# Will this change to a Trainium2 kernel pass its check?

The kernel runs 3 model parts in a row (pythia, phi, minicpm) on the 8 cores of one Trainium2 chip. It is written with Tile and Bass and kept as a source tree under src/, which a build step joins into one file. The check builds it, runs it in the instruction-level simulator with the race detector on, and compares the outputs with a reference. The source before the change passes.

## The change

~~~diff
--- a/src/common/base.py
+++ b/src/common/base.py
@@ -11,7 +11,7 @@
 GROUPS = [list(range(N_CORES))]
 ALL_CORES = ("core_a", "core_b", "hbm")
 STAGES = (
-    "pythia.head", "pythia.attention", "pythia.up", "pythia.down", "phi.up", "phi.qkv", "phi.down",
+    "pythia.head", "pythia.attention", "pythia.up", "pythia.down", "phi.up", "phi.norm", "phi.qk", "phi.v", "phi.down",
     "minicpm.queries", "minicpm.attention", "minicpm.mix", "minicpm.ffn",
 )
 
--- a/src/minicpm/plan.py
+++ b/src/minicpm/plan.py
@@ -3,8 +3,8 @@
 from src.minicpm.config import (
     B, BL, C, CORES, D, FL, H, HE, HL, HQ, KT_D, KT_F, KV, NB, NL, REM, ROT, ROW, ROW_END, ST, WD_CHUNKS, WG_CHUNKS, WQ_CHUNKS,
 )
-GIVEN, EARLY, FRONT, ATTENTION, MIX, FFN = (
-    "phi.qkv", "phi.down", "minicpm.queries", "minicpm.attention", "minicpm.mix", "minicpm.ffn",
+GIVEN, EARLY, CACHE, FRONT, ATTENTION, MIX, FFN = (
+    "phi.qk", "phi.v", "phi.down", "minicpm.queries", "minicpm.attention", "minicpm.mix", "minicpm.ffn",
 )
 def pairs(**shapes):
     return {k: v for name, shape in shapes.items() for k, v in each(name, [shape] * 2).items()}
@@ -13,7 +13,8 @@
     hold(EARLY, MIX, xs=[B, NL]),
     hold(EARLY, FRONT, gat=[P, KT_D], rows=[1, ROW_END], wkv=[P, KT_D, KV], wuk=[P, 2, HL * HE]),
     hold(EARLY, FRONT, **by_cut("wq", WQ_CHUNKS, lambda n: [P, n * HL * HQ + 32])),
-    hold(EARLY, ATTENTION, **each("rot", [[P, 32, ROT]] * 2), **each("lat", [[P, ST, C]] * BL)),
+    hold(EARLY, ATTENTION, rot0=[P, 32, ROT], lat0=[P, ST, C]),
+    hold(CACHE, ATTENTION, rot1=[P, 32, ROT], **{f"lat{i}": [P, ST, C] for i in range(1, BL)}),
     hold(FRONT, MIX, wuv=[P, 2, H, HE], wo=[P, 4, 5, NL]),
     hold(FRONT, FFN, **by_cut("wg", WG_CHUNKS, lambda n: [P, 2, n, FL])),
     hold(FRONT, FRONT, rope=[P, ROT]),
--- a/src/phi/plan.py
+++ b/src/phi/plan.py
@@ -3,37 +3,41 @@
 from src.phi.config import (
     CHUNKS, CW, D, DC, E, EARLY_CUTS, FIRST_CUTS, FL, HEAD, HL, JT, KC, KD, KS, NL, ROT, ROWS, SENDS, T, TT, UP_CUTS,
 )
-FIRST, EARLY, UP, QKV, DOWN = "pythia.up", "pythia.down", "phi.up", "phi.qkv", "phi.down"
+FIRST, EARLY, UP, NORM, QK, V, DOWN = "pythia.up", "pythia.down", "phi.up", "phi.norm", "phi.qk", "phi.v", "phi.down"
 TAIL, STORED = "minicpm.queries", "minicpm.attention"
 def w_up(n0, n1):
     return dict(list(by_cut("wup", UP_CUTS, lambda n: [P, n, FL]).items())[n0:n1])
 PLAN = [
     hold(FIRST, UP, **w_up(0, FIRST_CUTS)),
-    hold(EARLY, UP, x=[P, TT, D], gain_bias=[2 * KS, DC], biases=[1, len(ROWS), NL], **w_up(FIRST_CUTS, EARLY_CUTS)),
+    hold(EARLY, EARLY, gain_bias=[2 * KS, DC]),
+    hold(EARLY, UP, x=[P, TT, D], biases=[1, len(ROWS), NL], **w_up(FIRST_CUTS, EARLY_CUTS)),
     hold(EARLY, UP, cos=[P, TT, ROT], sin=[P, TT, ROT], bup=[P, JT]),
     hold(EARLY, UP, F32, stats=[P, TT, KS * 6], eps=[P, 1]),
-    hold(EARLY, QKV, F32, mask=[P, P]),
-    hold(UP, UP, **w_up(EARLY_CUTS, len(UP_CUTS))),
-    hold(EARLY, UP, xg0=[P, KC, TT, P + 2]),
-    hold(EARLY, UP, F32, gbf=[P, KD, 2]),
-    hold(UP, UP, xg1=[P, KD - KC, TT, P + 2], bout=[P, 2, NL], parts0=[P, 2, TT], parts1=[P, 2, TT]),
-    hold(UP, UP, F32, mv=[P, TT, 2], s32=[P, 2, TT], scaled=[P, KC, T]),
-    hold(UP, UP, F32, 2, shifts=[P, KC, T]),
-    hold(UP, QKV, hT=[P, KD, T], bqkv=[P, 3, NL], **each("wqk", [[P, 2, KC, NL]] * KS)),
-    hold(UP, QKV, F32, cos2=[P, TT, 2, ROT], sin2=[P, TT, 2, ROT]),
-    hold(UP, QKV, **each("wv", [[P, KC, NL]] * KS)),
-    hold(UP, QKV, F32, spread=[P, 2, T], saved=[P, JT, TT, P + 2], bupf=[P, JT], up_bias=[P, JT]),
+    hold(EARLY, NORM, xg0=[P, KC, TT, P + 2]),
+    hold(EARLY, NORM, F32, gbf=[P, KD, 2]),
+    hold(EARLY, V, F32, mask=[P, P]),
+    hold(UP, UP, bout=[P, 2, NL], parts0=[P, 2, TT], parts1=[P, 2, TT]),
+    hold(UP, UP, F32, mv=[P, TT, 2], s32=[P, 2, TT]),
+    hold(UP, NORM, xg1=[P, KD - KC, TT, P + 2], **w_up(EARLY_CUTS, len(UP_CUTS))),
+    hold(NORM, NORM, F32, scaled=[P, KC, T]),
+    hold(NORM, NORM, F32, 2, shifts=[P, KC, T]),
+    hold(UP, V, F32, cos2=[P, TT, 2, ROT], sin2=[P, TT, 2, ROT], spread=[P, 2, T], bupf=[P, JT]),
+    hold(UP, V, bqkv=[P, 3, NL]),
     hold(UP, DOWN, xres=[P, TT, NL]),
     hold(UP, DOWN, F32, bsum=[P, NL]),
-    hold(QKV, QKV, qk=[P, TT, 2 * HL, E], qkT=[E, 2 * HL, T]),
-    hold(QKV, QKV, F32, qk_full=[P, 2, NL], rot_a=[P, 2 * HL, 2 * ROT], rot_b=[P, 2 * HL, 2 * ROT]),
-    hold(QKV, QKV, F32, neg=[P, TT, HL]),
-    hold(QKV, DOWN, F32, sums=[P, TT, HL]),
-    hold(QKV, DOWN, p0=[P, HL, P], p1=[P, HL, T], v=[P, TT, NL], hid=[P, JT, T], **each("wo", [[P, D]] * 3)),
-    hold(QKV, DOWN, **each("wdown", [[P, D]] * JT)),
-    hold(QKV, DOWN, recv0=[P, N_CORES, CHUNKS, CW]),
-    hold(QKV, TAIL, recv1=[P, N_CORES, CHUNKS, CW]),
-    hold(QKV, STORED, rows_out0=[P, D], rows_out1=[P, D]),
+    hold(UP, QK, **each("wqk", [[P, 2, KC, NL]] * KS)),
+    hold(UP, V, **each("wv", [[P, KC, NL]] * KS)),
+    hold(NORM, V, F32, saved=[P, JT, TT, P + 2]),
+    hold(NORM, V, hT=[P, KD, T]),
+    hold(NORM, DOWN, **each("wdown", [[P, D]] * JT), **each("wo", [[P, D]] * 3)),
+    hold(QK, V, qk=[P, TT, 2 * HL, E], qkT=[E, 2 * HL, T]),
+    hold(QK, V, F32, qk_full=[P, 2, NL], rot_a=[P, 2 * HL, 2 * ROT], rot_b=[P, 2 * HL, 2 * ROT]),
+    hold(QK, V, F32, neg=[P, TT, HL], up_bias=[P, JT]),
+    hold(QK, DOWN, F32, sums=[P, TT, HL]),
+    hold(QK, DOWN, p0=[P, HL, P], p1=[P, HL, T], v=[P, TT, NL], hid=[P, JT, T]),
+    hold(QK, DOWN, recv0=[P, N_CORES, CHUNKS, CW]),
+    hold(QK, TAIL, recv1=[P, N_CORES, CHUNKS, CW]),
+    hold(QK, STORED, rows_out0=[P, D], rows_out1=[P, D]),
     hold(DOWN, DOWN, pT=[P, HL, 3 * P], mix=[P, TT, 3 * P], mixT0=[P, 3, P], mixT1=[P, 3, P]),
     hold(DOWN, DOWN, partial0=[P, N_CORES, CHUNKS, CW], head=[HEAD, NL]),
     hold(DOWN, DOWN, **{f"partial1{c0}": [P, N_CORES, c1 - c0, CW] for c0, c1 in SENDS}),
@@ -43,7 +47,9 @@
     banks(EARLY, EARLY, gains=5),
     banks(EARLY, UP, turned=(6, 7)),
     banks(UP, UP, up=(0, 1, 2, 3, 4, 5), spread=7),
-    banks(QKV, QKV, qk=(6, 0), qk_turned=(2, 5), scores=(6, 5, 0, 1), v=(3, 4)),
+    banks(QK, QK, qk=(6, 0)),
+    banks(QK, V, qk_turned=(2, 5), scores=(6, 5, 0, 1)),
+    banks(V, V, v=(3, 4)),
     banks(DOWN, DOWN, p_turned=(6, 0), mix=(1, 6), mix_turned=(0, 1)),
     banks(DOWN, DOWN, partial0=(7, 2, 5, 3, 4), partial1=(0, 6, 1, 7, 2, 5)),
 ]
--- a/src/phi/qkv.py
+++ b/src/phi/qkv.py
@@ -3,7 +3,6 @@
 from src.common.pe import product
 from src.phi.attention import exponentiate, row_max, scores, transpose_qk
 from src.phi.config import HL, KC, KD, NL, P, ROT, TT
-from src.phi.loads import down_loads, out_loads
 from src.phi.up import finish_up
 def project_qk(env, tt, *chunks):
     if 0 in chunks:
@@ -26,9 +25,8 @@
     src, out, n = full[:].rearrange("p i (h e) -> p (i h) e", h=HL), env.qk[:, tt, :, :], 2 * ROT
     rotate(env.dve, out[:, :, 0:n], src[:, :, 0:n], env.cos2[:, tt], env.sin2[:, tt], (env.rot_a, env.rot_b))
     copy(env.act, out[:, :, n:], src[:, :, n:])
-def run(env):
+def run_qk(env):
     env.qk_acc, env.v_acc, env.s = ([None] * TT for _ in range(3))
-    env.stream.run("phi_down_loads", down_loads(env))
     project_qk(env, 0, 0, 1, 2, 3)
     project_qk(env, 1, 0)
     project_qk(env, 0, 4)
@@ -43,7 +41,7 @@
         row_max(env, 0, pair)
         exponentiate(env, 0, pair)
     project_qk(env, 1, 4)
-    env.stream.run("phi_out_loads", out_loads(env))
+def run_v(env):
     finish_qk(env, 1)
     project_v(env, 0, 0, 18)
     transpose_qk(env, 1)
--- a/src/phi/up.py
+++ b/src/phi/up.py
@@ -3,7 +3,7 @@
 from src.common.heads import angle_tables
 from src.common.vectors import rows_to_all, sum_of_biases
 from src.phi.attention import mask_constant
-from src.phi.config import JT, KD, P, TT, UP_CUTS
+from src.phi.config import EARLY_CUTS, JT, KD, P, TT, UP_CUTS
 from src.phi.loads import qkv_loads, residual_loads
 from src.phi.norm import (
     constants, copy_gain_bias, finish_stats, normalize, rstd, scale_x, shift, spread_gain_bias, spread_stats, turn_x, xg,
@@ -87,15 +87,16 @@
     up(10, 12)
     spread_stats(env)
     env.pool.tensor_copy(out=env.bupf[:], in_=env.bup[:])
-    up(12, 14)
+    up(12, UP_CUTS[EARLY_CUTS][0])
+    beside.end()
+def run_norm(env):
     normalize(env, 0, 4)
     normalize(env, 4, 8)
-    up(14, 16)
+    project_up(env, 14, 16)
     normalize(env, 8, 12)
-    up(16, 18)
+    project_up(env, 16, 18)
     normalize(env, 12, 16)
     normalize(env, 16, 20)
-    up(18, 20, by_feature=True)
+    project_up(env, 18, 20, by_feature=True)
     save_up(env)
-    beside.end()
 
--- a/src/schedule.py
+++ b/src/schedule.py
@@ -57,13 +57,18 @@
     enter("phi.up")
     stores, sums, rows = pythia_down.tail(one)
     phi_up.run(two, Beside({0: [stores], 3: [sums], 8: [rows]}))
-    enter("phi.qkv")
+    enter("phi.norm")
+    stream.run("phi_down_loads", phi_loads.down_loads(two) + phi_loads.out_loads(two))
+    phi_up.run_norm(two)
+    enter("phi.qk")
     buffers = phi_exchanges.buffers(two) + minicpm_exchanges.buffers(three)
     exchange.open(Block(phi_exchanges.NAMES + minicpm_exchanges.NAMES, [t[:] for t in buffers], sent=0))
-    phi_qkv.run(two)
-    enter("phi.down")
+    phi_qkv.run_qk(two)
+    enter("phi.v")
     minicpm_queries.query_padding(three)
     stream.run("minicpm_early_loads", minicpm_loads.early_loads(three))
+    phi_qkv.run_v(two)
+    enter("phi.down")
     return phi_down.run(two, lambda rows: hand_to_minicpm(two, three, rows))
 def hand_to_minicpm(two, three, rows):
     arrived = hand_over(two, "next", three.x[:], rows.unsqueeze(1), own=(two.pool, three.xs[:].unsqueeze(1)))
~~~

## Review

The change cuts phi.norm from the end of phi.up, splits phi.qkv into phi.qk and phi.v, and moves loads and tiles between them. First question: which files and lines in src/ name the stages and the hold and banks helpers?

~~~text
$ grep -rnE 'STAGES|def hold|def banks|def enter|enter\(|phi\.qkv|QKV\b|GIVEN|EARLY_CUTS|FIRST_CUTS' src
src/schedule.py:40:    enter("pythia.head")
src/schedule.py:42:    enter("pythia.attention")
src/schedule.py:44:    enter("pythia.up")
src/schedule.py:47:    enter("pythia.down")
src/schedule.py:57:    enter("phi.up")
src/schedule.py:60:    enter("phi.qkv")
src/schedule.py:64:    enter("phi.down")
src/schedule.py:73:    enter("minicpm.queries")
src/schedule.py:79:    enter("minicpm.attention")
src/schedule.py:81:    enter("minicpm.mix")
src/schedule.py:83:    enter("minicpm.ffn")
src/common/base.py:13:STAGES = (
src/common/base.py:14:    "pythia.head", "pythia.attention", "pythia.up", "pythia.down", "phi.up", "phi.qkv", "phi.down",
src/common/arena.py:2:from src.common.base import BF16, F32, P, STAGES
src/common/arena.py:10:        self.name, self.first, self.last = name, STAGES.index(first), STAGES.index(last)
src/common/arena.py:14:        assert self.first <= stage <= self.last, f"{name} has no place in {STAGES[stage]}"
src/common/arena.py:40:def hold(first, last, /, dtype=BF16, bufs=1, **shapes):
src/common/arena.py:42:def banks(first, last, /, **numbers):
src/common/arena.py:78:    def enter(self, stage):
src/common/arena.py:79:        assert STAGES.index(stage) >= self.stage, f"{stage} is over"
src/common/arena.py:80:        self.stage = STAGES.index(stage)
src/common/arena.py:109:        needs = [sum(s.size for s in slots if s.first <= i <= s.last) for i in range(len(STAGES))]
src/common/arena.py:110:        return ", ".join(f"{stage} {n}" for stage, n in zip(STAGES, needs))
src/common/consts.py:3:from src.common.base import F32, P, STAGES
src/common/consts.py:4:FIRST, LAST = STAGES[0], STAGES[-1]
src/phi/config.py:10:FIRST_CUTS = 6
src/phi/config.py:11:EARLY_CUTS = 9
src/phi/plan.py:4:    CHUNKS, CW, D, DC, E, EARLY_CUTS, FIRST_CUTS, FL, HEAD, HL, JT, KC, KD, KS, NL, ROT, ROWS, SENDS, T, TT, UP_CUTS,
src/phi/plan.py:6:FIRST, EARLY, UP, QKV, DOWN = "pythia.up", "pythia.down", "phi.up", "phi.qkv", "phi.down"
src/phi/plan.py:11:    hold(FIRST, UP, **w_up(0, FIRST_CUTS)),
src/phi/plan.py:12:    hold(EARLY, UP, x=[P, TT, D], gain_bias=[2 * KS, DC], biases=[1, len(ROWS), NL], **w_up(FIRST_CUTS, EARLY_CUTS)),
src/phi/plan.py:15:    hold(EARLY, QKV, F32, mask=[P, P]),
src/phi/plan.py:16:    hold(UP, UP, **w_up(EARLY_CUTS, len(UP_CUTS))),
src/phi/plan.py:22:    hold(UP, QKV, hT=[P, KD, T], bqkv=[P, 3, NL], **each("wqk", [[P, 2, KC, NL]] * KS)),
src/phi/plan.py:23:    hold(UP, QKV, F32, cos2=[P, TT, 2, ROT], sin2=[P, TT, 2, ROT]),
src/phi/plan.py:24:    hold(UP, QKV, **each("wv", [[P, KC, NL]] * KS)),
src/phi/plan.py:25:    hold(UP, QKV, F32, spread=[P, 2, T], saved=[P, JT, TT, P + 2], bupf=[P, JT], up_bias=[P, JT]),
src/phi/plan.py:28:    hold(QKV, QKV, qk=[P, TT, 2 * HL, E], qkT=[E, 2 * HL, T]),
src/phi/plan.py:29:    hold(QKV, QKV, F32, qk_full=[P, 2, NL], rot_a=[P, 2 * HL, 2 * ROT], rot_b=[P, 2 * HL, 2 * ROT]),
src/phi/plan.py:30:    hold(QKV, QKV, F32, neg=[P, TT, HL]),
(57 lines in all)
~~~

The grep pointed to src/common/arena.py lines 10 to 110 for placement and to src/phi/plan.py for the lifetimes. How does the arena place slots, check stage access, and split PSUM banks?

~~~text
$ cat -n src/common/arena.py | sed -n '1,80p'
1	from math import prod
2	from src.common.base import BF16, F32, P, STAGES
3	SBUF_BYTES = 212832
4	ALIGN = 32
5	N_BANKS = 8
6	BANK = 2048
7	SIZE = {BF16: 2}
8	class Stay:
9	    def __init__(self, name, first, last):
10	        self.name, self.first, self.last = name, STAGES.index(first), STAGES.index(last)
11	    def meets(self, other):
12	        return self.first <= other.last and other.first <= self.last
13	    def check(self, name, stage):
14	        assert self.first <= stage <= self.last, f"{name} has no place in {STAGES[stage]}"
15	class Slot(Stay):
16	    def __init__(self, name, shape, dtype, first, last, bufs):
17	        super().__init__(name, first, last)
18	        self.shape, self.dtype, self.bufs = shape, dtype, bufs
19	        self.offset, self.made, self.tile = 0, 0, None
20	    @property
21	    def step(self):
22	        return -(-prod(self.shape[1:]) * SIZE.get(self.dtype, 4) // ALIGN) * ALIGN
23	    @property
24	    def size(self):
25	        return self.step * self.bufs
26	    @property
27	    def end(self):
28	        return self.offset + self.size
29	class Banks(Stay):
30	    def __init__(self, name, first, last, numbers):
31	        super().__init__(name, first, last)
32	        self.numbers, self.taken = numbers if isinstance(numbers, tuple) else (numbers,), 0
33	        assert all(0 <= n < N_BANKS for n in self.numbers), name
34	    def next(self):
35	        self.taken += 1
36	        return self.numbers[(self.taken - 1) % len(self.numbers)]
37	    def of(self, i):
38	        self.taken += 1
39	        return self.numbers[i]
40	def hold(first, last, /, dtype=BF16, bufs=1, **shapes):
41	    return [Slot(name, shape, dtype, first, last, bufs) for name, shape in shapes.items()]
42	def banks(first, last, /, **numbers):
43	    return [Banks(name, first, last, n) for name, n in numbers.items()]
44	def each(name, shapes):
45	    return {f"{name}{i}": shape for i, shape in enumerate(shapes)}
46	def by_cut(name, cuts, shape):
47	    return each(name, (shape(k1 - k0) for k0, k1 in cuts))
48	def find_cut(cuts, k):
49	    return next((i, k - k0) for i, (k0, k1) in enumerate(cuts) if k0 <= k < k1)
50	def pack_in_order(slots):
51	    placed = []
52	    for slot in slots:
53	        slot.offset = 0
54	        for other in sorted((o for o in placed if o.meets(slot)), key=lambda o: o.offset):
55	            if slot.end > other.offset:
56	                slot.offset = max(slot.offset, other.end)
57	        placed.append(slot)
58	    return max(s.end for s in placed)
59	def pack(slots, tries=400):
60	    order = sorted(slots, key=lambda s: (-s.size, s.first, s.name))
61	    for _ in range(tries):
62	        size = pack_in_order(order)
63	        if size <= SBUF_BYTES:
64	            break
65	        order.sort(key=lambda s: s.end <= SBUF_BYTES)
66	    return size
67	class Arena:
68	    def __init__(self, stack, tc, plans):
69	        stays = [(f"{layer}.{s.name}", s) for layer, plan in plans.items() for part in plan for s in part]
70	        self.slots = {name: s for name, s in stays if isinstance(s, Slot)}
71	        self.banks = {name: s for name, s in stays if isinstance(s, Banks)}
72	        assert len(self.slots) + len(self.banks) == len(stays), "a plan has a name twice"
73	        size = pack(self.slots.values())
74	        assert size <= SBUF_BYTES, f"the plan needs {size} bytes: {self.usage()}"
75	        self.sbuf = stack.enter_context(tc.sbuf_pool(name="arena", bufs=1))
76	        self.psum = stack.enter_context(tc.psum_pool(name="banks", bufs=1))
77	        self.stage = 0
78	    def enter(self, stage):
79	        assert STAGES.index(stage) >= self.stage, f"{stage} is over"
80	        self.stage = STAGES.index(stage)
~~~

The remaining lines of src/common/arena.py, from 80, hold the tile requests and the sums named at lines 109 and 110. What do they check, and what is reported when the packing fails?

~~~text
$ cat -n src/common/arena.py | sed -n '80,150p'
80	        self.stage = STAGES.index(stage)
81	    def make(self, name):
82	        s = self.slots[name]
83	        s.check(name, self.stage)
84	        offset = s.offset + s.made % s.bufs * s.step
85	        s.made += 1
86	        return self.sbuf.tile(s.shape, s.dtype, name=name.replace(".", "_"), offset=offset)
87	    def tile(self, name):
88	        s = self.slots.get(name)
89	        if s is None:
90	            assert name + "0" in self.slots, f"no plan has {name}"
91	            return [self.tile(f"{name}{i}") for i in range(len(self.slots)) if f"{name}{i}" in self.slots]
92	        if s.tile is None:
93	            s.tile = self.make(name)
94	        s.check(name, self.stage)
95	        return s.tile
96	    def which(self, name):
97	        self.banks[name].check(name, self.stage)
98	        return self.banks[name]
99	    def bank(self, name, shape, dtype=F32):
100	        offset = self.which(name).next() * BANK
101	        return self.psum.tile(shape, dtype, name=name.replace(".", "_"), offset=offset)
102	    def every_bank(self, name):
103	        return [self.psum.tile([P, BANK // 4], F32, name=f"{name}_bank{n}", offset=n * BANK) for n in range(N_BANKS)]
104	    def finish(self):
105	        idle = [name for name, s in self.slots.items() if not s.made] + [n for n, b in self.banks.items() if not b.taken]
106	        assert not idle, f"nobody asks for {idle}"
107	    def usage(self):
108	        slots = self.slots.values()
109	        needs = [sum(s.size for s in slots if s.first <= i <= s.last) for i in range(len(STAGES))]
110	        return ", ".join(f"{stage} {n}" for stage, n in zip(STAGES, needs))
~~~

The arena places all slots by stage interval and checks stage at each tile request; the build asserts when a tile is asked outside it. The import in src/phi/up.py names src/phi/norm.py. Which tiles do normalize, scale_x, shift, rstd, spread_stats and copy_gain_bias request?

~~~text
$ cat -n src/phi/norm.py | sed -n '1,80p'
1	from src.common.base import ALU, BF16
2	from src.common.evacuate import add, copy, multiply, scale_slices, split
3	from src.common.norm import chunk_stats, inverse_deviation, mean_and_variance
4	from src.common.pe import product, transpose
5	from src.common.vectors import columns_by_slice
6	from src.phi.config import DC, EPS, KC, KS, P, T, TT
7	def constants(env):
8	    env.dve.memset(env.eps[:], EPS)
9	def spread_gain_bias(env):
10	    acc = env.bank("gains", [P, KC, 2 * KS])
11	    columns_by_slice(env, acc, env.gain_bias[:], KC)
12	    src = acc[:].rearrange("p i (v c) -> p c i v", v=2)
13	    copy(env.act, env.gbf[:].rearrange("p (c i) v -> p c i v", c=KS), src)
14	    copy(env.act, env.xg0[:, :, 0, P:], src[:, 0])
15	def copy_gain_bias(env):
16	    copy(env.pool, env.xg1[:, :, 0, P:], env.gbf[:, KC:, :])
17	def xg(env, k0, k1):
18	    return env.xg0[:, k0:k1] if k0 < KC else env.xg1[:, k0 - KC : k1 - KC]
19	def turn_x(env, c):
20	    env.turned = env.bank("turned", [P, KC, TT, P], BF16)
21	    for i in range(KC):
22	        for tt in range(TT):
23	            src = env.x[:, tt, c * DC : (c + 1) * DC].rearrange("t (p k) -> t k p", k=KC)[:, i, :]
24	            transpose(env, [(env.turned[:, i, tt, :], src)])
25	def scale_x(env, c):
26	    ks = range(c * KC, (c + 1) * KC)
27	    outs = [xg(env, k, k + 1)[:, 0, :, 0:P] for k in ks]
28	    scale_slices([env.act], outs, [env.turned[:, i] for i in range(KC)], [env.gbf[:, k, 0:1] for k in ks])
29	def norm_stats(env, tt):
30	    chunk_stats(env, env.stats[:, tt, :], [env.x[:, tt, c * DC : (c + 1) * DC] for c in range(KS)])
31	def finish_stats(env):
32	    mv, s = env.mv, env.s32
33	    for tt in range(TT):
34	        mean_and_variance(env, mv[:, tt, :], env.stats[:, tt, :])
35	    inverse_deviation(env, s[:, 0, :], mv[:, :, 1], env.eps[:])
36	    env.dve.scalar_tensor_tensor(out=s[:, 1, :], in0=mv[:, :, 0], scalar=-1.0, in1=s[:, 0, :], op0=ALU.mult, op1=ALU.mult)
37	    split(env, env.parts[0][:], env.parts[1][:], s[:])
38	def spread_stats(env):
39	    acc = env.bank("spread", [P, 2, T])
40	    for v in range(2):
41	        for tt in range(TT):
42	            for i, part in enumerate(env.parts):
43	                column = part[:, v, tt : tt + 1].to_broadcast([P, P])
44	                product(env, acc[:, v, tt * P : (tt + 1) * P], column, env.ident[:], i, 2)
45	    copy(env.dve, env.spread[:], acc[:])
46	def rstd(env):
47	    return env.spread[:, 0, :].rearrange("p (t c) -> p t c", t=TT)
48	def shift(env):
49	    return env.spread[:, 1, :].rearrange("p (t c) -> p t c", t=TT)
50	def normalize(env, k0, k1):
51	    n = k1 - k0
52	    shifts, scaled = env.fresh("shifts"), env.scaled
53	    gains, biases = ([env.gbf[:, k, v : v + 1] for k in range(k0, k1)] for v in range(2))
54	    scale_slices([env.act], [shifts[:, i, :] for i in range(n)], [env.spread[:, 1, :]] * n, gains, biases)
55	    out = scaled[:, 0:n, :].rearrange("p n (t c) -> p n t c", t=TT)
56	    multiply(env.dve, out, xg(env, k0, k1)[:, :, :, 0:P], rstd(env).unsqueeze(1).to_broadcast([P, n, TT, P]))
57	    add(env.dve, env.hT[:, k0:k1, :], scaled[:, 0:n, :], shifts[:, 0:n, :])
~~~

The lifetime lines of src/phi/plan.py that the change leaves in place have not been shown in full. What do the whole plan and its banks look like before the change?

~~~text
$ cat -n src/phi/plan.py | sed -n '1,60p'
1	from src.common.arena import banks, by_cut, each, hold
2	from src.common.base import F32, N_CORES, P
3	from src.phi.config import (
4	    CHUNKS, CW, D, DC, E, EARLY_CUTS, FIRST_CUTS, FL, HEAD, HL, JT, KC, KD, KS, NL, ROT, ROWS, SENDS, T, TT, UP_CUTS,
5	)
6	FIRST, EARLY, UP, QKV, DOWN = "pythia.up", "pythia.down", "phi.up", "phi.qkv", "phi.down"
7	TAIL, STORED = "minicpm.queries", "minicpm.attention"
8	def w_up(n0, n1):
9	    return dict(list(by_cut("wup", UP_CUTS, lambda n: [P, n, FL]).items())[n0:n1])
10	PLAN = [
11	    hold(FIRST, UP, **w_up(0, FIRST_CUTS)),
12	    hold(EARLY, UP, x=[P, TT, D], gain_bias=[2 * KS, DC], biases=[1, len(ROWS), NL], **w_up(FIRST_CUTS, EARLY_CUTS)),
13	    hold(EARLY, UP, cos=[P, TT, ROT], sin=[P, TT, ROT], bup=[P, JT]),
14	    hold(EARLY, UP, F32, stats=[P, TT, KS * 6], eps=[P, 1]),
15	    hold(EARLY, QKV, F32, mask=[P, P]),
16	    hold(UP, UP, **w_up(EARLY_CUTS, len(UP_CUTS))),
17	    hold(EARLY, UP, xg0=[P, KC, TT, P + 2]),
18	    hold(EARLY, UP, F32, gbf=[P, KD, 2]),
19	    hold(UP, UP, xg1=[P, KD - KC, TT, P + 2], bout=[P, 2, NL], parts0=[P, 2, TT], parts1=[P, 2, TT]),
20	    hold(UP, UP, F32, mv=[P, TT, 2], s32=[P, 2, TT], scaled=[P, KC, T]),
21	    hold(UP, UP, F32, 2, shifts=[P, KC, T]),
22	    hold(UP, QKV, hT=[P, KD, T], bqkv=[P, 3, NL], **each("wqk", [[P, 2, KC, NL]] * KS)),
23	    hold(UP, QKV, F32, cos2=[P, TT, 2, ROT], sin2=[P, TT, 2, ROT]),
24	    hold(UP, QKV, **each("wv", [[P, KC, NL]] * KS)),
25	    hold(UP, QKV, F32, spread=[P, 2, T], saved=[P, JT, TT, P + 2], bupf=[P, JT], up_bias=[P, JT]),
26	    hold(UP, DOWN, xres=[P, TT, NL]),
27	    hold(UP, DOWN, F32, bsum=[P, NL]),
28	    hold(QKV, QKV, qk=[P, TT, 2 * HL, E], qkT=[E, 2 * HL, T]),
29	    hold(QKV, QKV, F32, qk_full=[P, 2, NL], rot_a=[P, 2 * HL, 2 * ROT], rot_b=[P, 2 * HL, 2 * ROT]),
30	    hold(QKV, QKV, F32, neg=[P, TT, HL]),
31	    hold(QKV, DOWN, F32, sums=[P, TT, HL]),
32	    hold(QKV, DOWN, p0=[P, HL, P], p1=[P, HL, T], v=[P, TT, NL], hid=[P, JT, T], **each("wo", [[P, D]] * 3)),
33	    hold(QKV, DOWN, **each("wdown", [[P, D]] * JT)),
34	    hold(QKV, DOWN, recv0=[P, N_CORES, CHUNKS, CW]),
35	    hold(QKV, TAIL, recv1=[P, N_CORES, CHUNKS, CW]),
36	    hold(QKV, STORED, rows_out0=[P, D], rows_out1=[P, D]),
37	    hold(DOWN, DOWN, pT=[P, HL, 3 * P], mix=[P, TT, 3 * P], mixT0=[P, 3, P], mixT1=[P, 3, P]),
38	    hold(DOWN, DOWN, partial0=[P, N_CORES, CHUNKS, CW], head=[HEAD, NL]),
39	    hold(DOWN, DOWN, **{f"partial1{c0}": [P, N_CORES, c1 - c0, CW] for c0, c1 in SENDS}),
40	    hold(DOWN, DOWN, F32, total0=[P, NL], two=[P, 2, NL], inverse=[P, TT, HL]),
41	    hold(DOWN, TAIL, F32, total1=[P, NL]),
42	    hold(DOWN, DOWN, four=[P, 4, NL]),
43	    banks(EARLY, EARLY, gains=5),
44	    banks(EARLY, UP, turned=(6, 7)),
45	    banks(UP, UP, up=(0, 1, 2, 3, 4, 5), spread=7),
46	    banks(QKV, QKV, qk=(6, 0), qk_turned=(2, 5), scores=(6, 5, 0, 1), v=(3, 4)),
47	    banks(DOWN, DOWN, p_turned=(6, 0), mix=(1, 6), mix_turned=(0, 1)),
48	    banks(DOWN, DOWN, partial0=(7, 2, 5, 3, 4), partial1=(0, 6, 1, 7, 2, 5)),
49	]
~~~

The diff shows src/phi/qkv.py only in part. Which tiles and banks does each half, run_qk and run_v, request, and where does finish_up run?

~~~text
$ cat -n src/phi/qkv.py | sed -n '1,75p'
1	from src.common.evacuate import add, copy
2	from src.common.heads import rotate
3	from src.common.pe import product
4	from src.phi.attention import exponentiate, row_max, scores, transpose_qk
5	from src.phi.config import HL, KC, KD, NL, P, ROT, TT
6	from src.phi.loads import down_loads, out_loads
7	from src.phi.up import finish_up
8	def project_qk(env, tt, *chunks):
9	    if 0 in chunks:
10	        env.qk_acc[tt] = env.bank("qk", [P, 2, 512])
11	    for c in chunks:
12	        for k in range(c * KC, (c + 1) * KC):
13	            for i in range(2):
14	                h = env.hT[:, k, tt * P : (tt + 1) * P]
15	                product(env, env.qk_acc[tt][:, i, :NL], h, env.wqk[c][:, i, k % KC, :], k, KD)
16	def project_v(env, tt, k0, k1):
17	    if k0 == 0:
18	        env.v_acc[tt] = env.bank("v", [P, NL])
19	    for k in range(k0, k1):
20	        product(env, env.v_acc[tt][:], env.hT[:, k, tt * P : (tt + 1) * P], env.wv[k // KC][:, k % KC, :], k, KD)
21	def finish_v(env, tt):
22	    add(env.dve, env.v[:, tt, :], env.v_acc[tt][:], env.bqkv[:, 2, :])
23	def finish_qk(env, tt):
24	    full = env.qk_full
25	    add(env.dve, full[:], env.qk_acc[tt][:, :, :NL], env.bqkv[:, 0:2, :])
26	    src, out, n = full[:].rearrange("p i (h e) -> p (i h) e", h=HL), env.qk[:, tt, :, :], 2 * ROT
27	    rotate(env.dve, out[:, :, 0:n], src[:, :, 0:n], env.cos2[:, tt], env.sin2[:, tt], (env.rot_a, env.rot_b))
28	    copy(env.act, out[:, :, n:], src[:, :, n:])
29	def run(env):
30	    env.qk_acc, env.v_acc, env.s = ([None] * TT for _ in range(3))
31	    env.stream.run("phi_down_loads", down_loads(env))
32	    project_qk(env, 0, 0, 1, 2, 3)
33	    project_qk(env, 1, 0)
34	    project_qk(env, 0, 4)
35	    finish_up(env, 0, 5)
36	    finish_qk(env, 0)
37	    finish_up(env, 5, 7)
38	    project_qk(env, 1, 1, 2)
39	    transpose_qk(env, 0)
40	    project_qk(env, 1, 3)
41	    scores(env, 0)
42	    for pair in range(2):
43	        row_max(env, 0, pair)
44	        exponentiate(env, 0, pair)
45	    project_qk(env, 1, 4)
46	    env.stream.run("phi_out_loads", out_loads(env))
47	    finish_qk(env, 1)
48	    project_v(env, 0, 0, 18)
49	    transpose_qk(env, 1)
50	    finish_up(env, 7, 10)
51	    project_v(env, 0, 18, 20)
52	    project_v(env, 1, 0, 4)
53	    scores(env, 1)
54	    for pair in range(2):
55	        row_max(env, 1, pair)
56	        exponentiate(env, 1, pair)
57	    finish_v(env, 0)
58	    project_v(env, 1, 4, 20)
59	    finish_v(env, 1)
~~~

The import in src/phi/qkv.py names src/phi/attention.py. Which tiles and banks do scores, row_max, exponentiate, transpose_qk and mask_constant use?

~~~text
$ cat -n src/phi/attention.py | sed -n '1,75p'
1	from src.common.base import BF16
2	from src.common.evacuate import add, copy
3	from src.common.heads import turn_heads
4	from src.common.pe import product, transpose
5	from src.common.softmax import causal_mask, divide_sums, exponentials, negated_max
6	from src.phi.config import E, HL, MASKED, NL, P, SCALE, TT
7	PAIRS = [slice(h, h + 2) for h in range(0, HL, 2)]
8	def mask_constant(env):
9	    causal_mask(env, env.mask[:], MASKED)
10	def transpose_qk(env, tt):
11	    turn_heads(env, "qk_turned", env.qkT[:, :, tt * P : (tt + 1) * P], env.qk[:, tt, :, :], env.dve)
12	def scores(env, tt):
13	    n = (tt + 1) * P
14	    env.s[tt] = [env.bank("scores", [P, 2, n]) for _ in PAIRS]
15	    for h in range(HL):
16	        env.pe.matmul(
17	            env.s[tt][h // 2][:, h % 2, :], env.qkT[:, h, tt * P : (tt + 1) * P], env.qkT[:, HL + h, 0:n], start=True,
18	            stop=True,
19	        )
20	def row_max(env, tt, pair):
21	    s, diagonal = env.s[tt][pair], slice(tt * P, (tt + 1) * P)
22	    add(env.dve, s[:, :, diagonal], s[:, :, diagonal], env.mask[:].unsqueeze(1).to_broadcast([P, 2, P]))
23	    negated_max(env, env.neg[:, tt, PAIRS[pair]], s[:], SCALE)
24	def exponentiate(env, tt, pair):
25	    for i in range(2):
26	        h = PAIRS[pair].start + i
27	        exponentials(
28	            env, env.p[tt][:, h, :], env.s[tt][pair][:, i, :], SCALE, env.neg[:, tt, h : h + 1],
29	            env.sums[:, tt, h : h + 1],
30	        )
31	def transpose_p(env, pair):
32	    heads = PAIRS[pair]
33	    tp = env.bank("p_turned", [P, 2, 3, P], BF16)
34	    blocks = list(enumerate(((0, 0), (0, 1), (1, 1))))
35	    src = lambda i, rb, tt: env.p[tt][:, heads.start + i, rb * P : (rb + 1) * P]
36	    transpose(env, [(tp[:, i, b, :], src(i, rb, tt)) for i in range(2) for b, (rb, tt) in blocks])
37	    copy(env.act if pair else env.dve, env.pT[:, heads, :], tp[:].rearrange("p h b c -> p h (b c)"))
38	def mix_values(env, tt):
39	    av = env.bank("mix", [P, HL, E])
40	    blocks = ((0, 0),) if tt == 0 else ((0, 1), (1, 2))
41	    for h in range(HL):
42	        for n, (rb, b) in enumerate(blocks):
43	            v = env.v[:, rb, h * E : (h + 1) * E]
44	            product(env, av[:, h, :], env.pT[:, h, b * P : (b + 1) * P], v, n, len(blocks))
45	    out, column = env.mix[:, tt, :], lambda tile: tile[:, tt, :].unsqueeze(2)
46	    divide_sums(env, out[:, 0:NL].rearrange("p (h e) -> p h e", h=HL), av[:], column(env.sums), column(env.inverse))
47	    copy(env.pool, out[:, NL:], out[:, 2 * P : NL])
48	def turn_mix(env, tt):
49	    ps = env.bank("mix_turned", [P, 3, P], BF16)
50	    transpose(env, [(ps[:, j, :], env.mix[:, tt, j * P : (j + 1) * P]) for j in range(3)])
51	    copy(env.act, env.mixT[tt][:], ps[:])
~~~

The phi lines show gain_bias and shifts stay within their new stages. The schedule calls minicpm_loads.early_loads in phi.v after the change, and lat and rot are split between phi.v and phi.down. Which tiles do early_loads and cache_loads request?

~~~text
$ cat -n src/minicpm/loads.py | sed -n '1,70p'
1	from src.common.base import P
2	from src.common.stream import Load, cut_loads, k_major, load
3	from src.common.vectors import as_row
4	from src.minicpm.config import D, FL, HL, HQ, KT_F, ROW_COS, ROW_GC, ROW_SIN, WD_CHUNKS, WG_CHUNKS, WQ_CHUNKS
5	MIX_ROW, X2_ROW, DOWN_ROW = 4096, 2048, 5120
6	def latents(env, i):
7	    tile, src = env.numbered("lat", i), env.ins["lat_past"].rearrange("b (p t) c -> b p (t c)", p=P)[i]
8	    return load(tile, src, tile[:].rearrange("p t c -> p (t c)"))
9	def rope_keys(env, pair):
10	    tile, src = env.numbered("rot", pair), env.ins["rot_past"][2 * pair : 2 * pair + 2]
11	    return load(tile, src.rearrange("b (p t) r -> (b p) (t r)", t=32), tile[:].rearrange("p t r -> p (t r)"))
12	def flat(weight):
13	    return weight.rearrange("(p t) n -> p (t n)", p=P)
14	def gains(ap):
15	    return ap.rearrange("(p t) -> p t", p=P)
16	def early_loads(env):
17	    ins, rows, width = env.ins, env.rows, HL * HQ
18	    w = flat(ins["w_q"])
19	    pieces = lambda tile, a, b: [(tile[:, 0 : (b - a) * width], w[:, a * width : b * width])]
20	    w_q = cut_loads(env, "wq", WQ_CHUNKS, pieces)
21	    row = lambda at, src: (rows[:, at : at + src.shape[-1]], src)
22	    return [
23	        load(env.gat, gains(ins["g_a"])),
24	        load(env.gmt, gains(ins["g_m"])),
25	        Load([rows], [row(ROW_COS, ins["cos"][:, :]), row(ROW_SIN, ins["sin"][:, :]), row(ROW_GC, as_row(ins["g_c"]))]),
26	        w_q[0],
27	        load(env.wuk, ins["w_uk"].rearrange("(p k) h e -> p k (h e)", p=P)),
28	        load(env.wkv, k_major(ins["w_kv"], p=P)),
29	        *w_q[1:],
30	        rope_keys(env, 0),
31	        latents(env, 0),
32	    ]
33	def cache_loads(env):
34	    return [latents(env, 1), rope_keys(env, 1), latents(env, 2), latents(env, 3)]
35	def gate_up(env):
36	    w = [flat(env.ins[name]) for name in ("w_gate", "w_up")]
37	    pieces = lambda tile, a, b: [(tile[:, j].rearrange("p t n -> p (t n)"), w[j][:, a * FL : b * FL]) for j in range(2)]
38	    return cut_loads(env, "wg", WG_CHUNKS, pieces, rows=(None, None, MIX_ROW, X2_ROW))
39	def main_loads(env):
40	    ins = env.ins
41	    w_o = ins["w_o"].rearrange("(j q c) n -> q j (c n)", j=4, c=5)
42	    return [
43	        load(env.wuv, ins["w_uv"].rearrange("(p k) h e -> p k h e", p=P)),
44	        load(env.wo, w_o, env.wo[:].rearrange("p j c n -> p j (c n)")),
45	        *gate_up(env),
46	    ]
47	def down_loads(env):
48	    w = env.ins["w_down"]
49	    tiles = w[0 : KT_F * P, :].rearrange("(p t) n -> p t n", p=P)
50	    pieces = lambda tile, a, b: [(tile[:].rearrange("p t n -> p (t n)"), flat(w[0 : KT_F * P, :])[:, a * D : b * D])]
51	    chunks = cut_loads(env, "wd", WD_CHUNKS, pieces, rows=(DOWN_ROW, DOWN_ROW, None))
52	    half = lambda n: load(env.wdl[n], tiles[:, KT_F - 1, D // 2 * n : D // 2 * n + D // 2])
53	    return [load(env.wdr, w[KT_F * P :, :]), *chunks, half(0), half(1)]
~~~

The diff shows only part of src/minicpm/plan.py, where EARLY moves to phi.v and CACHE becomes phi.down. Which other tiles are held from GIVEN, EARLY or FRONT?

~~~text
$ cat -n src/minicpm/plan.py | sed -n '1,60p'
1	from src.common.arena import banks, by_cut, each, hold
2	from src.common.base import F32, P
3	from src.minicpm.config import (
4	    B, BL, C, CORES, D, FL, H, HE, HL, HQ, KT_D, KT_F, KV, NB, NL, REM, ROT, ROW, ROW_END, ST, WD_CHUNKS, WG_CHUNKS, WQ_CHUNKS,
5	)
6	GIVEN, EARLY, FRONT, ATTENTION, MIX, FFN = (
7	    "phi.qkv", "phi.down", "minicpm.queries", "minicpm.attention", "minicpm.mix", "minicpm.ffn",
8	)
9	def pairs(**shapes):
10	    return {k: v for name, shape in shapes.items() for k, v in each(name, [shape] * 2).items()}
11	PLAN = [
12	    hold(GIVEN, FRONT, x=[B, D]),
13	    hold(EARLY, MIX, xs=[B, NL]),
14	    hold(EARLY, FRONT, gat=[P, KT_D], rows=[1, ROW_END], wkv=[P, KT_D, KV], wuk=[P, 2, HL * HE]),
15	    hold(EARLY, FRONT, **by_cut("wq", WQ_CHUNKS, lambda n: [P, n * HL * HQ + 32])),
16	    hold(EARLY, ATTENTION, **each("rot", [[P, 32, ROT]] * 2), **each("lat", [[P, ST, C]] * BL)),
17	    hold(FRONT, MIX, wuv=[P, 2, H, HE], wo=[P, 4, 5, NL]),
18	    hold(FRONT, FFN, **by_cut("wg", WG_CHUNKS, lambda n: [P, 2, n, FL])),
19	    hold(FRONT, FRONT, rope=[P, ROT]),
20	    hold(FRONT, FRONT, F32, cs=[P, 2], nsin=[P, 1]),
21	    hold(FRONT, ATTENTION, sel4=[B, BL], sel=[B, BL, 64], idp=[P, 2, H], gcb=[P, C]),
22	    hold(FRONT, ATTENTION, F32, mask=[B, CORES], cm=[B, KV], sm=[B, ROT], m7=[B, 2]),
23	    hold(FRONT, FFN, ones=[P, P], s4=[P, B]),
24	    hold(EARLY, FFN, gmt=[P, KT_D]),
25	    hold(FRONT, FFN, F32, mhalf=[P, BL]),
26	    hold(FRONT, FRONT, sqjunk=[B, D], xt=[P, KT_D, B], wukt=[HE, HL, 2, P], qt=[HQ, HL * B]),
27	    hold(FRONT, FRONT, F32, ssum=[B, 1], ra=[B, 1], rab=[B, HQ], rat=[HQ, B]),
28	    hold(FRONT, ATTENTION, qsend=[B, HL * ROW], kvsend=[B, KV]),
29	    hold(FRONT, ATTENTION, qe=[P, 2, BL, 64], qr=[P, BL, 64]),
30	    hold(GIVEN, ATTENTION, qrecv=[B, HL * ROW], kvrecv=[B, KV]),
31	    hold(GIVEN, MIX, mrecv=[P, 640]),
32	    hold(GIVEN, FFN, x2t=[P, KT_D, B], precv=[P, CORES, NB], orow=[B, D]),
33	    hold(ATTENTION, ATTENTION, rott=[P, BL * 4, P], **each("kt", [[P, ST, P, 2]] * BL)),
34	    hold(ATTENTION, ATTENTION, dexp=[B, CORES, KV], junk=[P, C], nlat=[P, 2, C + ROT], ncol=[P, 2, 6]),
35	    hold(ATTENTION, ATTENTION, F32, nrow=[B, KV], nturn=[B, ROT], ssq=[P, 2], rst=[P, 2], snew=[P, 2]),
36	    hold(ATTENTION, ATTENTION, pm=[P, 8, P, 2]),
37	    hold(ATTENTION, ATTENTION, **pairs(ptw=[P, 2, 8, H, 2], dg=[P, 2, H])),
38	    hold(ATTENTION, ATTENTION, F32, **pairs(mx=[P, 4], m4=[P, 1], nb=[P, 1], sums=[P, 5])),
39	    hold(ATTENTION, ATTENTION, F32, **pairs(total=[P, 1], rs=[P, 1], rsb=[P, 2, H])),
40	    hold(ATTENTION, MIX, ctxt=[P, 2, BL, H]),
41	    hold(MIX, MIX, mixrow=[P, 640], mixt=[P, 5, 4, B]),
42	    hold(MIX, FFN, part=[P, NL], x2s=[B, KT_D, B], wdr=[REM, D]),
43	    hold(MIX, FFN, **by_cut("wd", WD_CHUNKS, lambda n: [P, n, D]), wdl0=[P, D // 2], wdl1=[P, D // 2]),
44	    hold(FFN, FFN, F32, gz=[P, 224], r2=[P, 1]),
45	    hold(FFN, FFN, h2t=[P, KT_D, B], sq2=[P, KT_D, B], sqs=[P, B], hid=[P, 224], hidt=[P, KT_F, B], hidr=[REM, B]),
46	    hold(FFN, FFN, psend=[P, CORES, NB], fin=[P, NB]),
47	    banks(FRONT, FRONT, x_turned=(0, 1), q=6, vectors=5, rms=7, latent=2, w_uk_turned=(3, 4)),
48	    banks(FRONT, FRONT, absorbed=(0, 1), rotated=7, sums_before=2),
49	    banks(ATTENTION, ATTENTION, rope_turned=(0, 5), early_turned=(2, 3, 4, 5, 0, 1, 2, 3), lat_turned=(4, 5, 6, 7)),
50	    banks(ATTENTION, ATTENTION, newest=(6, 7), newest_turned=7, newest_scores=7, q_turned=(4, 0, 1)),
51	    banks(ATTENTION, ATTENTION, scores0=(0, 1, 2, 3), scores1=(4, 5, 6, 7)),
52	    banks(ATTENTION, ATTENTION, weights0=(0, 1, 2, 3), weights1=(1, 3, 4, 5, 1, 3), context=(0, 2), spread=(2, 6)),
53	    banks(MIX, MIX, mixed=(0, 1, 2), mix_turned=(7, 0, 1, 3, 4), w_o=(2, 6), x2_turned=(3, 4)),
54	    banks(MIX, FFN, gate_up=5, out=6),
55	    banks(FFN, FFN, squares=7, hid_turned=(0, 1, 3, 4), shares=(2, 7, 0)),
56	]
~~~

early_loads asks for rot0 and lat0, and cache_loads for the other lat and rot tiles, which matches the split. run now stops at UP_CUTS[EARLY_CUTS][0] while run_norm starts at 14. What is UP_CUTS at index 9, and what are the sizes?

~~~text
$ cat -n src/phi/config.py | sed -n '1,45p'
1	from src.common.base import ALL_CORES, N_CORES, P
2	T = 256
3	TT = T // P
4	D = 2560
5	KC = 4
6	KD = D // P
7	KS = KD // KC
8	DC = P * KC
9	UP_CUTS = (*((k, k + 1) for k in range(4)), *((k, k + 2) for k in range(4, KD, 2)))
10	FIRST_CUTS = 6
11	EARLY_CUTS = 9
12	HEADS = 32
13	HL = HEADS // N_CORES
14	E = 80
15	ROT = 16
16	NL = HL * E
17	FL = 10240 // N_CORES
18	JT = FL // P
19	CHUNKS = 5
20	CW = NL // CHUNKS
21	REST = NL - 2 * P
22	ROWS = ("b_q", "b_k", "b_v", "b_o", "b_down")
23	SCALE = 0.111803399
24	EPS = 1e-5
25	MASKED = -1e30
26	SENDS = ((0, 2), (2, 4), (4, 5))
27	HEAD = 32
28	def input_shard_spec():
29	    by_column, by_entry = (None, ALL_CORES), (ALL_CORES,)
30	    return {
31	        "w_q": by_column, "b_q": by_entry,
32	        "w_k": by_column, "b_k": by_entry,
33	        "w_v": by_column, "b_v": by_entry,
34	        "w_o": (ALL_CORES, None), "b_o": by_entry,
35	        "w_up": by_column, "b_up": by_entry,
36	        "w_down": (ALL_CORES, None), "b_down": by_entry,
37	    }
~~~

Index 9 of UP_CUTS is (14, 16), so the split covers each slice once. The remaining question is capacity: which dimensions does src/minicpm/config.py give for the tiles now held in phi.qk and phi.v?

~~~text
$ cat -n src/minicpm/config.py | sed -n '1,50p'
1	from src.common.base import ALL_CORES, N_CORES
2	CORES = N_CORES
3	B = 32
4	BL = 4
5	D = 2560
6	KT_D = 20
7	HL = 5
8	H = 40
9	HQ = 96
10	HE = 64
11	ROT = 32
12	C = 256
13	ROW = C + ROT
14	KV = 36
15	ST = 16
16	NL = 320
17	FL = 800
18	KT_F = 6
19	REM = 32
20	NB = 80
21	EPS = 1e-6
22	SCALE = 0.102062073
23	WQ_CHUNKS = ((0, 14), (14, 20))
24	WG_CHUNKS = ((0, 5), (5, 10), (10, 15), (15, 20))
25	WD_CHUNKS = ((0, 2), (2, 4), (4, 5))
26	ROW_GC = 0
27	ROW_COS = ROW_GC + C
28	ROW_SIN = ROW_COS + 32
29	ROW_END = ROW_SIN + 32
30	WARM = dict(
31	    FRONT=(7, 9), ROPE_KEYS=(6, 2), LATENTS=(0, 1), QUERIES=(2, 4), THIN2=(2, 1), THIN4=(4, 1), THIN6=(6, 1),
32	    TAIL=(3, 1), BEFORE_FETCH=(5, 10), MIX=(2, 9), X2=(0, 31), ACTIVATION=(2, 4), SHARES=(0, 6),
33	)
34	def input_shard_spec():
35	    return {
36	        "w_q": (None, ALL_CORES),
37	        "w_kv": (None, ALL_CORES),
38	        "lat_past": (ALL_CORES, None, None),
39	        "rot_past": (ALL_CORES, None, None),
40	        "w_uk": (None, ALL_CORES, None),
41	        "w_o": (None, ALL_CORES),
42	        "w_gate": (None, ALL_CORES),
43	        "w_up": (None, ALL_CORES),
44	        "w_down": (ALL_CORES, None),
45	    }
~~~

The constants in src/common/consts.py are held from the first to the last stage. What bytes do they add in every stage?

~~~text
$ cat -n src/common/consts.py | sed -n '1,45p'
1	from concourse.masks import make_identity
2	from src.common.arena import hold
3	from src.common.base import F32, P, STAGES
4	FIRST, LAST = STAGES[0], STAGES[-1]
5	PLAN = [
6	    hold(FIRST, LAST, ident=[P, P], zeros=[P, 512]),
7	    hold(FIRST, LAST, F32, identf=[P, P]),
8	]
9	class Constants:
10	    def __init__(self, arena, nc):
11	        self.nc = nc
12	        self.ident, self.zeros, self.identf = (arena.tile(f"common.{name}") for name in ("ident", "zeros", "identf"))
13	    def prepare(self):
14	        self.nc.vector.memset(self.zeros[:], 0.0)
15	        make_identity(self.nc, self.ident[:])
16	    def prepare_late(self):
17	        self.nc.vector.tensor_copy(out=self.identf[:], in_=self.ident[:])
~~~

The slots of the common, phi and MiniCPM plans sum to 201504 bytes in phi.v and 203008 in phi.down, below 212832.

## Verdict

1. The change cuts phi.norm from the end of phi.up, splits phi.qkv into phi.qk and phi.v, starts wdown and wo loads earlier and moves the first MiniCPM loads ahead of run_v.
2. Work: UP_CUTS[9] is (14, 16), so run and run_norm cover each slice once.
3. Stages: gain_bias is read by spread_gain_bias, whose bank gains is confined to pythia.down. normalize uses xg, gbf, scaled and shifts in phi.norm; wqk ends with run_qk; early_loads asks for rot0 and lat0, cache_loads for the rest. arena.py checks these requests, and the shown uses of these tiles stay inside their intervals.
4. PSUM: qk_acc[1], which spans banks 0 and 1, is read by finish_qk before scores for token tile 1 take these two banks, as before.
5. Exchange buffers are opened at phi.qk; the library code ordering their old bytes was not read, so this stays open, likely safe.
6. Capacity weighs most: the summed slots come to 203008 bytes in phi.down (unchanged), and 201504 in phi.v, against 212832. Packing gaps were not simulated; a fit is likely within 400 tries, but open.

Forecast: passes.

## The check

~~~text
tile_stack_pythia_phi_minicpm.py: 49 modules, 2634 lines
Relative error of output 0 in the simulator: 3.905e-03
Relative error of output 1 in the simulator: 5.742e-03
Relative error of output 2 in the simulator: 7.369e-03
1 passed
~~~

## What the pass rests on

The check passed, so the packing and buffer orders left open held on this run. The merged section has 13 loads on ten semaphores, so the wait_ge in stream.py line 28 now guards wo. What does lib/concourse/race_detector.pyi report for unordered increments?

~~~text
$ cat -n lib/concourse/race_detector.pyi | sed -n '20,80p'
(library or docs, not printed)
~~~

The readers of the merged loads must also be known. Which lines in src/ read wdown and wo of the phi layer, or start Stream.run with a name?

~~~text
$ grep -rnE 'env\.wdown|env\.wo\b|stream\.run\(|numbered\("wdown|numbered\("wo' src
src/pythia/down.py:11:        env.pe.matmul(ps, env.mixT[:, j, ts], env.wo[j][:, cs], start=(j == 0), stop=False)
src/pythia/down.py:16:                    env.pe.matmul(ps, env.mixR[:, ts], env.wo[2][:, cs], start=False, stop=False)
src/pythia/down.py:31:        through_with = [*env.wdn, *env.wo, env.mixT, env.mixR, *env.hid]
src/pythia/head.py:46:    env.stream.run("pythia_head_loads", head_loads(env))
src/pythia/up.py:33:    env.stream.run("pythia_down_loads", down_loads(env))
src/pythia/loads.py:42:    pieces = [(env.wo[min(j, 2)][a:b, :], w_o[bass.ds(at, b - a), :]) for j, (a, b, at) in enumerate(rows)]
src/pythia/loads.py:43:    w_o_loads = [Load([env.wo[0]], pieces[0:1]), Load([env.wo[1]], pieces[1:2]), Load([env.wo[2]], pieces[2:4])]
src/schedule.py:46:    stream.run("phi_first_loads", phi_loads.first_loads(two))
src/schedule.py:51:    stream.run("phi_early_loads", phi_loads.early_loads(two))
src/schedule.py:61:    stream.run("phi_down_loads", phi_loads.down_loads(two) + phi_loads.out_loads(two))
src/schedule.py:69:    stream.run("minicpm_early_loads", minicpm_loads.early_loads(three))
src/schedule.py:75:    three.stream.run("minicpm_cache_loads", minicpm_loads.cache_loads(three), arrived)
src/schedule.py:81:    stream.run("minicpm_main_loads", minicpm_loads.main_loads(three), quiet)
src/phi/down.py:17:        last = env.pe.matmul(acc, env.hid[:, j, tokens], columns(env.wdown[j][:], c, slots), start=start, stop=stop)
src/phi/down.py:21:        w = columns(env.wo[j][:], c, slots)
src/phi/down.py:27:        env.pe.matmul(acc, env.mixT[tt][rows, 2, :], columns(env.wo[2][rows, :], c, slots), start=start, stop=False)
src/phi/down.py:68:    finished = [env.hid, env.mixT[tt], tile, *env.wdown, *env.wo]
src/phi/up.py:71:    env.stream.run("phi_qkv_loads", qkv_loads(env))
src/phi/loads.py:32:    return [load(w, src[:, j, :]) for j, w in enumerate(env.wdown)]
src/phi/loads.py:35:    halves = [(env.wo[2][rows, :], rest) for rows in (slice(0, REST), slice(P - REST, P))]
src/phi/loads.py:36:    return [*(load(env.wo[j], src[j * P : (j + 1) * P, :]) for j in range(2)), Load([env.wo[2]], halves)]
src/minicpm/mix.py:38:                rows, w = slice(32 * j, 32 * j + 32), env.wo[:, j, c, columns]
src/minicpm/mix.py:64:    env.stream.run("minicpm_down_loads", down_loads(env), x2_ready)
src/minicpm/loads.py:44:        load(env.wo, w_o, env.wo[:].rearrange("p j c n -> p j (c n)")),
~~~

The stub lines named the SemaphoreRace class but not its rule for increments. Lines 17, 21 and 27 of src/phi/down.py read wdown and wo after the loads of the merged section. The patch drops the ring wait in that section alone. Does the check report a semaphore race, a build refusal, or a pass?

The change joins ten wdown loads and three wo loads in one section, so the ring of ten semaphores wraps: wo0, wo1 and wo2 increment semaphores of wdown0, wdown1 and wdown2. Before, ten loads did not wrap. The wait_ge at src/common/stream.py line 28 keeps the second load of a semaphore back until the first is complete. Without it in this section both loads can increment one semaphore in flight, so 16 no longer proves wdown0 loaded; the race detector should raise SemaphoreRace.

~~~diff
--- a/src/common/stream.py
+++ b/src/common/stream.py
@@ -24,7 +24,7 @@
                 wait_for(self.tc, self.tc.active_crit_inst, after, "stream gate")
             for item in loads:
                 sem, n = self.sems.pop(0), counts.pop(0)
-                if n:
+                if n and name != "phi_down_loads":
                     self.queue.wait_ge(sem, n)
                 for piece in item.start(self.queue, row):
                     piece.then_inc(sem, 16)
~~~

The build likely accepts the kernel and the run ends in a SemaphoreRace on one of the weights semaphores, where the increments of a wdown load and a wo load are unordered for the wait at 16.

~~~text
tile_stack_pythia_phi_minicpm.py: 49 modules, 2634 lines
E   concourse.bass_interp.WorkerRaceCondition: Worker process crashed during simulation: 2 (exit code 1), 3 (exit code 1), 4 (exit code 1), 5 (exit code 1), 6 (exit code 1), 7 (exit code 1), 8 (exit code 1)
E   Worker 2 raised bass_rust.SemaphoreRace: PE (I-8730) waits for semaphore $101 weights0 >= 192, which can be met by SP (I-8258) (incremented it to 192) and also by SP (I-8268) (incremented it to 208): on hardware the wait may pass after either.
E   (The other workers' errors are in this exception's `raised`, and on stderr.)
1 failed
~~~

## Why

The change joins ten wdown loads and three wo loads in the section phi_down_loads. Stream in src/common/stream.py takes its ten semaphores in turn, so the last three loads reuse those of the first three, and wait_ge holds the queue ahead of each reuse. The changed kernel passed. With that wait dropped in this section alone, worker 2 raised SemaphoreRace: a PE wait for weights0 >= 192 could be met by SP's increment to 192 or by its increment to 208. The message names the loads only by instruction: SP (I-8258) and SP (I-8268). The runs do not isolate the new stage intervals, the packing, the exchange buffers or the earlier MiniCPM loads. In these runs the kernel passed with a wait ahead of each later load on a semaphore already used in its section, and failed when phi_down_loads lost that wait.

Read before the verdict: src/common/arena.py:1-80, src/common/arena.py:80-150, src/phi/norm.py:1-80, src/phi/plan.py:1-60, src/phi/qkv.py:1-75, src/phi/attention.py:1-75, src/minicpm/loads.py:1-70, src/minicpm/plan.py:1-60, src/phi/config.py:1-45, src/minicpm/config.py:1-50, src/common/consts.py:1-45.
